# Will this change to a Trainium2 kernel pass its check?

The kernel runs 3 model parts in a row (opt350, modernb, gemma1b) on the 8 cores of one Trainium2 chip. It is written with Tile and Bass and kept as a source tree under src/, which a build step joins into one file. The check builds it, runs it in the instruction-level simulator with the race detector on, and compares the outputs with a reference. The source before the change passes.

## The change

~~~diff
--- a/src/common/colnorm.py
+++ b/src/common/colnorm.py
@@ -1,4 +1,6 @@
 from concourse import mybir
+from src.common.ahead import warm
+from src.common.power import power
 ALU = mybir.AluOpType
 Square = mybir.ActivationFunctionType.Square
 def sum_tiles(cx, bank, src, ready):
@@ -8,27 +10,13 @@
     for j in range(tiles):
         last = pe.eng.matmul(bank, lhsT=cx.ones[:], rhs=src[:, j, :], start=j == 0, stop=j == tiles - 1)
     return pe.tick(last)
-def sum_down(cx, cell, src, ones, ready):
-    pe = cx.pe
-    pe.see(*ready)
-    tiles = src.shape[1]
-    for j in range(tiles):
-        last = pe.eng.matmul(cell, lhsT=src[:, j, :], rhs=ones[:, 0:1], start=j == 0, stop=j == tiles - 1)
-    return pe.tick(last)
-def spread_power(cx, t, n, cell, wide, count, eps, ready):
-    pe, dve, pool = cx.pe, cx.dve, cx.pool
-    dve.see(*ready)
-    pool.see(dve.tick(dve.eng.tensor_scalar(t.ms[0:n, :], cell, 1.0 / count, eps, op0=ALU.mult, op1=ALU.add)))
-    dve.see(pool.tick(pool.eng.tensor_tensor(t.rstd[0:n, :], t.ms[0:n, :], cx.mhalf[0:n, 0:1], ALU.pow)))
-    mark = dve.tick(dve.eng.tensor_scalar_mul(t.diag[0:n, 0:n], cx.ident32[0:n, 0:n], t.rstd[0:n, 0:1]))
-    pe.see(mark)
-    return pe.tick(pe.eng.matmul(wide, lhsT=cx.ones32[0:n, :], rhs=t.diag[0:n, 0:n], start=True, stop=True))
 def norm_tiles(cx, t, out, v, gain, eps, bank, ready):
     act, dve = cx.act, cx.dve
     tiles, n = v.shape[1], v.shape[2]
     act.see(*ready)
     rounded = act.tick(act.eng.copy(t.vb[:], v))
     mark = sum_tiles(cx, bank[:, 0:n], t.vb[:], [rounded])
+    warm(cx, 2, cx.ring.peek(cx.pe))
     dve.see(rounded)
     dve.do(dve.eng.tensor_copy(t.c[:], v))
     dve.see(mark)
@@ -38,9 +26,8 @@
     squared = act.tick(act.eng.activation(t.sqb[:], t.c[:], Square))
     dve.see(c)
     dve.tick(dve.eng.tensor_tensor(t.cg[:], t.c[:], gain.unsqueeze(2).to_broadcast([128, tiles, n]), ALU.mult))
-    mark = sum_down(cx, bank[0:n, n:n + 1], t.sqb[:], cx.ones, [squared])
-    wide = bank[:, 2 * n:3 * n]
-    mark = spread_power(cx, t, n, bank[0:n, n:n + 1], wide, 128 * tiles, eps, [mark])
-    dve.see(mark)
-    return dve.tick(dve.eng.tensor_tensor(out, t.cg[:], wide.unsqueeze(1).to_broadcast([128, tiles, n]), ALU.mult))
+    mark = sum_tiles(cx, bank[:, n:2 * n], t.sqb[:], [squared])
+    warm(cx, 2, cx.ring.peek(cx.pe))
+    dve.see(power(cx, t.wide[:], bank[:, n:2 * n], 1.0 / (128 * tiles), eps, [mark]), dve.last())
+    return dve.tick(dve.eng.tensor_tensor(out, t.cg[:], t.wide[:].unsqueeze(1).to_broadcast([128, tiles, n]), ALU.mult))
 
--- a/src/common/consts.py
+++ b/src/common/consts.py
@@ -2,6 +2,7 @@
 from src.common.arena import BF, F32
 ALU = mybir.AluOpType
 OUT = -(2.0 ** 100)
+EPSILONS = (1e-5, 1e-6, 0.0)
 def place_consts(cx):
     m = cx.mem
     cx.ident = m.place("ident", "const", 0, [128, 128])
@@ -12,8 +13,8 @@
     cx.vrows = m.place("vrows", "const", 1664, [128, 128])
     cx.vcols = m.place("vcols", "const", 1920, [128, 128], F32)
     cx.spare = m.place("spare", "const", 7424, [1, 16], F32)
-    cx.mhalf = m.place("mhalf", "const", 9760, [128, 48], F32)
-    return [cx.ident, cx.ones, cx.ident32, cx.ones32, cx.odd, cx.vrows, cx.mhalf]
+    cx.mhalf = m.place("mhalf", "const", 9760, [128, 1], F32)
+    cx.eps = {eps: m.place(f"eps{i}", "const", 9792 + 32 * i, [128, 1], F32) for i, eps in enumerate(EPSILONS)}
 def diagonal(cx, t, rows, cols, step=1, first=0):
     pool = cx.pool
     pool.do(pool.eng.memset(t[:], 0.0))
@@ -25,6 +26,8 @@
     cx.marks["ident"] = diagonal(cx, cx.ident, 128, 128)
     cx.marks["ones"] = pool.tick(pool.eng.memset(cx.ones[:], 1.0))
     pool.tick(pool.eng.memset(cx.mhalf[:], -0.5))
+    for eps in EPSILONS:
+        cx.marks["eps"] = pool.tick(pool.eng.memset(cx.eps[eps][:], eps))
     cx.marks["odd"] = diagonal(cx, cx.odd, 96, 48, step=2, first=1)
 def build_consts32(cx):
     pool = cx.pool
--- a/src/common/exchange.py
+++ b/src/common/exchange.py
@@ -67,7 +67,7 @@
         here, read = cc.sems
         for arm in cx.tc.SwitchCoreId(POOL, n=512):
             me = arm.logical % 8
-            targets = [d for d in (1, 2, -1, -2) if 0 <= me - d < 8]
+            targets = [d for d in (2, 1, -1, -2) if 0 <= me - d < 8]
             far = [d for d in targets if (me - d) // 4 != me // 4]
             near = [d for d in targets if d not in far]
             for i, d in enumerate([*near[:2], *far, *near[2:]]):
--- a/src/common/norm.py
+++ b/src/common/norm.py
@@ -1,4 +1,5 @@
 from concourse import mybir
+from src.common.power import power
 ALU = mybir.AluOpType
 Identity = mybir.ActivationFunctionType.Identity
 class Stats:
@@ -9,16 +10,18 @@
         self.rows, m = rows, 6 * chunks
         self.pair, self.mean, self.var = s[:, m:m + 2], s[:, m:m + 1], s[:, m + 1:m + 2]
         self.rstd, self.off = s[:, m + 2:m + 3], s[:, m + 3:m + 4]
-def row_stats(cx, st, parts, eps):
-    dve, pool = cx.dve, cx.pool
+def row_stats(cx, st, parts, eps, off=False):
+    dve = cx.dve
     for c, (src, mark) in enumerate(parts):
         dve.see(mark)
         dve.tick(dve.eng.bn_stats(st.word[c], src))
     dve.see(dve.last())
-    dve.do(dve.eng.bn_aggr(st.pair, st.words))
-    pool.see(dve.tick(dve.eng.tensor_scalar_add(st.var, st.var, eps)))
-    rstd = pool.do(pool.eng.tensor_tensor(st.rstd, st.var, cx.mhalf[0:st.rows, 0:1], ALU.pow))
-    return rstd, pool.tick(pool.eng.tensor_scalar(st.off, st.mean, st.rstd, -1.0, op0=ALU.mult, op1=ALU.mult))
+    mark = dve.tick(dve.eng.bn_aggr(st.pair, st.words))
+    rstd = power(cx, st.rstd, st.var, 1.0, eps, [mark])
+    if not off:
+        return rstd, None
+    dve.see(rstd)
+    return rstd, dve.tick(dve.eng.tensor_scalar(st.off, st.mean, st.rstd, -1.0, op0=ALU.mult, op1=ALU.mult))
 def scale_rows(lane, cx, out, src, st, ready):
     lane.see(*ready)
     if lane is cx.act:
--- /dev/null
+++ b/src/common/power.py
@@ -0,0 +1,9 @@
+from concourse import mybir
+Ln = mybir.ActivationFunctionType.Ln
+Exp = mybir.ActivationFunctionType.Exp
+def power(cx, out, src, scale, eps, ready):
+    act = cx.act
+    act.see(cx.marks["eps"], *ready)
+    act.do(act.eng.activation(out, src, Ln, bias=cx.eps[eps][0:out.shape[0], :], scale=scale))
+    return act.tick(act.eng.activation(out, out, Exp, scale=-0.5))
+
--- a/src/common/rings.py
+++ b/src/common/rings.py
@@ -9,10 +9,12 @@
         self.turn = i + 1
         pe.see(*self.credit[i])
         return i, self.duos[i]
-    def peek(self, pe):
+    def next(self, pe):
         i = self.turn % len(self.duos)
         pe.see(*self.credit[i])
-        return self.duos[i]
+        return i, self.duos[i]
+    def peek(self, pe):
+        return self.next(pe)[1]
     def give(self, i, *marks):
         self.credit[i] = marks
 class Side:
--- a/src/gemma1b/cache.py
+++ b/src/gemma1b/cache.py
@@ -5,10 +5,10 @@
 ALU = mybir.AluOpType
 X = mybir.AxisListType.X
 TURNS = [(s, f, b) for s in range(OWN) for f in (0, 1) for b in range(BLK)]
-def turn_keys(cx, t, *lanes):
+def turn_keys(cx, t, *lanes, stay=False):
     pe, ring = cx.pe, cx.ring
     out = t.kT[:].rearrange("p s f b c -> p (s f b c)")
-    r, duo = ring.take(pe)
+    r, duo = ring.next(pe) if stay else ring.take(pe)
     ends = []
     for half, lane in enumerate(lanes):
         lo = t.turned_keys
--- a/src/gemma1b/heads.py
+++ b/src/gemma1b/heads.py
@@ -1,20 +1,15 @@
 from concourse import mybir
 from src.common.consts import column
 from src.common.matmul import standing
+from src.common.power import power
 from src.gemma1b.config import BLK, D, E, EPS, OWN, TOK
 ALU = mybir.AluOpType
 X = mybir.AxisListType.X
 Square = mybir.ActivationFunctionType.Square
 N = 6 * TOK
-def weights(cx, t):
-    pool = cx.pool
-    for i, (v, qk) in enumerate(((0.0, 1.0 / E), (1.0 / D, EPS / D), (EPS, EPS * EPS))):
-        pool.do(pool.eng.memset(t.parts6[0:N, i:i + 1], qk))
-        pool.do(pool.eng.memset(t.parts6[0:TOK, i:i + 1], v))
-    return pool.last()
 def project(cx, t, w, y1T, ready):
     pe, dve, ring = cx.pe, cx.dve, cx.ring
-    dve.see(t.weighted, *ready)
+    dve.see(*ready)
     gain = lambda lo, hi: t.gain[:, 0, lo:hi].unsqueeze(2).to_broadcast([128, hi - lo, TOK])
     dve.tick(dve.eng.tensor_tensor(t.xq[:, 0:6, :], y1T[:], gain(0, 6), ALU.mult))
     pe.see(dve.tick(dve.eng.tensor_tensor(t.xq[:, 6:9, :], y1T[:, 0:3, :], gain(6, 9), ALU.mult)))
@@ -27,56 +22,50 @@
     dve.tick(dve.eng.tensor_tensor(t.xsq[:, 0:6, :], y1T[:], y1T[:], ALU.mult))
     dve.do(dve.eng.tensor_tensor(t.xsq[:, 6:9, :], y1T[:, 0:3, :], y1T[:, 0:3, :], ALU.mult))
     dve.do(dve.eng.tensor_reduce(t.xsum[:], t.xsq[:].rearrange("p j c -> p c j"), X, ALU.add))
-    summed = dve.tick(dve.eng.tensor_copy(t.xsum6[:], t.xsum[:].unsqueeze(1).to_broadcast([128, 6, TOK])))
+    for heads, scale in ((slice(0, 1), 1.0), (slice(1, 6), EPS)):
+        n = heads.stop - heads.start
+        summed = dve.tick(dve.eng.tensor_scalar(t.xsum6[:, heads], t.xsum[:].unsqueeze(1).to_broadcast([128, n, TOK]), scale / D,
+                                                scale * EPS / 128, op0=ALU.mult, op1=ALU.add))
     return r, duo, full, summed
 def heads(cx, t, y1T, projected):
-    pe, act, dve, pool, ring = cx.pe, cx.act, cx.dve, cx.pool, cx.ring
+    pe, act, dve, ring = cx.pe, cx.act, cx.dve, cx.ring
     r, duo, full, summed = projected
     raw = duo[:, 0:2 * N].rearrange("p (h f c) -> p h f c", h=6, f=2)
+    s, cells = ring.take(pe)
+    pe.see(summed)
+    pe.eng.matmul(cells[:, 0:N], lhsT=cx.ones32[:], rhs=t.xsum6[:].rearrange("p h c -> p (h c)"), start=True, stop=False)
     act.see(full)
-    squared = act.tick(act.eng.activation(t.sq6[:], raw, Square))
+    squared = act.tick(act.eng.activation(t.sq6[:], raw[:, 1:6], Square, scale=E ** -0.5))
     by_core = lambda x: x.rearrange("p a (r c) -> p a r c", r=8)
     x = t.pack[:, :, 24:36].rearrange("p r (j c) -> p j r c", j=6)
-    read = act.tick(act.eng.copy(t.vraw[:], raw[:, 0]))
+    dve.see(squared)
+    with cx.nc.allow_low_precision(reason="only the result of the sum is bf16"):
+        part = dve.tick(dve.eng.tensor_reduce(t.part6[:], t.sq6[:].rearrange("p h f c -> p h c f"), X, ALU.add))
+    pe.see(part)
+    sums = pe.tick(pe.eng.matmul(cells[:, TOK:N], lhsT=cx.ones[:], rhs=t.part6[:].rearrange("p h c -> p (h c)"), start=False,
+                                 stop=True))
+    factor = power(cx, t.wide6[:].rearrange("p h c -> p (h c)"), cells[:, 0:N], 1.0, 0.0, [sums])
     copied = act.tick(act.eng.copy(x, by_core(y1T[:])))
-    s, cells = ring.take(pe)
-    pe.see(summed)
-    dve.see(pe.tick(pe.eng.matmul(cells[0:N, 0:1], lhsT=t.xsum6[:].rearrange("p h c -> p (h c)"), rhs=cx.ones32[:, 0:1],
-                                  start=True, stop=True)))
-    dve.tick(dve.eng.tensor_scalar(t.ms6[:], cells[0:N, 0:1], t.parts6[0:N, 1:2], t.parts6[0:N, 2:3], op0=ALU.mult, op1=ALU.add))
-    dve.see(squared)
-    part = dve.tick(dve.eng.tensor_reduce(t.part6[:], t.sq6[:].rearrange("p h f c -> p h c f"), X, ALU.add))
-    dve.see(read)
-    qk = raw[:, 1:6]
     gain = t.gqk[:].unsqueeze(3).to_broadcast([128, 5, 2, TOK])
-    dve.do(dve.eng.tensor_tensor(t.qk[:], qk, gain, ALU.mult))
-    pe.see(part)
-    sums = pe.tick(pe.eng.matmul(cells[0:N, 512:513], lhsT=t.part6[:].rearrange("p h c -> p (h c)"), rhs=cx.ones32[:, 0:1],
-                                 start=True, stop=True))
-    dve.see(sums)
-    pool.see(dve.tick(dve.eng.tensor_scalar(t.ms6[:], cells[0:N, 512:513], t.parts6[0:N, 0:1], t.ms6[:], op0=ALU.mult, op1=ALU.add)))
-    factor = pool.tick(pool.eng.tensor_tensor(t.rstd6[:], t.ms6[:], cx.mhalf[0:N, 0:1], ALU.pow))
+    dve.do(dve.eng.tensor_tensor(t.qk[:], raw[:, 1:6], gain, ALU.mult))
     dve.do(dve.eng.tensor_scalar_mul(t.turn[:], t.qk[:], column(cx, "gemma1b_sin")))
     cos = column(cx, "gemma1b_cos")
     dve.tick(dve.eng.scalar_tensor_tensor(t.turned[:, :, 0, :], t.qk[:, :, 0, :], cos, t.turn[:, :, 1, :],
                                           op0=ALU.mult, op1=ALU.subtract))
     dve.tick(dve.eng.scalar_tensor_tensor(t.turned[:, :, 1, :], t.qk[:, :, 1, :], cos, t.turn[:, :, 0, :],
                                           op0=ALU.mult, op1=ALU.add))
-    dve.see(factor)
-    pe.see(dve.tick(dve.eng.tensor_scalar_mul(t.diag6[:], cx.ident32[0:N, 0:N], t.rstd6[:, 0:1])))
-    dve.see(pe.tick(pe.eng.matmul(cells[:, 0:N], lhsT=cx.ones32[0:N, :], rhs=t.diag6[:], start=True, stop=True)))
-    wide = by_core(cells[:, 0:N].rearrange("p (h c) -> p h c", h=6))
+    dve.see(factor, dve.last())
+    wide = by_core(t.wide6[:])
     for f in (0, 1):
         out = t.pack[:, :, 8 * f:8 * f + 8].rearrange("p r (h c) -> p h r c", h=4)
         dve.tick(dve.eng.tensor_tensor(out, by_core(t.turned[:, 0:4, f, :]), wide[:, 1:5], ALU.mult))
     last = []
-    dve.see(copied)
-    for at, src, h in ((16, t.turned[:, 4, :, :], 5), (20, t.vraw, 0)):
+    for at, src, h in ((16, t.turned[:, 4, :, :], 5), (20, raw[:, 0], 0)):
         out = t.pack[:, :, at:at + 4].rearrange("p r (f c) -> p f r c", f=2)
-        factor = wide[:, h].unsqueeze(1).to_broadcast([128, 2, 8, OWN])
-        last.append(dve.tick(dve.eng.tensor_tensor(out, by_core(src[:]), factor, ALU.mult)))
-    ring.give(r, last[1], copied)
-    ring.give(s, last[1])
+        scale = wide[:, h].unsqueeze(1).to_broadcast([128, 2, 8, OWN])
+        last.append(dve.tick(dve.eng.tensor_tensor(out, by_core(src), scale, ALU.mult)))
+    ring.give(r, last[1], squared)
+    ring.give(s, factor)
     return last[1], copied
 def new_value(cx, t, v, ready):
     pe, act, ring = cx.pe, cx.act, cx.ring
--- a/src/gemma1b/layer.py
+++ b/src/gemma1b/layer.py
@@ -7,11 +7,9 @@
 from src.gemma1b.finish import finish, residual
 from src.gemma1b.heads import heads, new_value
 from src.gemma1b.heads import project as project_tokens
-from src.gemma1b.heads import weights as factor_weights
 from src.gemma1b.mlp import choose, down, hidden, shares
 from src.gemma1b.project import project
 from src.modernb import plan as modernb_plan
-Exp = mybir.ActivationFunctionType.Exp
 Gelu = mybir.ActivationFunctionType.Gelu_apprx_tanh
 def begin(cx, g):
     plan.load_gain(cx, g)
@@ -23,7 +21,7 @@
 def turn_waiting(cx, g):
     cache.turn_keys(cx, g, cx.dve)
 def turn_norming(cx, g):
-    for _ in range(4):
+    for _ in range(2):
         cache.turn_keys(cx, g, cx.act, cx.act)
 def key_weights(cx, g, m, t, sent):
     modernb_plan.load(cx, m, 3, [sent])
@@ -36,28 +34,28 @@
     modernb_plan.load(cx, m, 4, [sent])
     plan.mlp_load(cx, g, "wgate", [], OTHERS, WITH_MODERNB)
     g.w.update(cx.stream.run(plan.projections(cx, g, ("wk", "wq")), after=[t.down_free], who=ZERO))
+def turn_rest(cx, g, m):
+    for _ in range(2):
+        cache.turn_keys(cx, g, cx.dve, cx.act, stay=True)
     values(cx, g, 0, g.keys_turned)
     g.w["wo"] = cx.stream.load(*plan.rows(cx, "w_o", g.wo[:]), after=[m.kv_used])
 WITH_MODERNB = 2
 AHEAD = 5
 def mlp_weights(cx, g, m):
-    for who in (ZERO, OTHERS):
-        plan.mlp_load(cx, g, "wup", [m.up_free], who)
+    plan.mlp_load(cx, g, "wup", [m.up_free], OTHERS)
     plan.mlp_load(cx, g, "wdown", [m.picked], OTHERS, 0, AHEAD)
 def small(cx, g):
     cache.clear_new(cx, g)
-    g.weighted = factor_weights(cx, g)
     cache.gains(cx, g)
 def tokens(cx, g, m):
     with section(cx, "gemma1b_tokens"):
         cx.pe.see(*g.w["wgate"])
         projected = project_tokens(cx, g, g.w, m.y1T, [m.picked])
         marks = heads(cx, g, m.y1T, projected)
-        for name in ("wgate", "wdown"):
+        for name in ("wgate", "wup", "wdown"):
             plan.mlp_load(cx, g, name, [marks[0]], ZERO)
 def attention(cx, g):
     with section(cx, "gemma1b_attention"):
-        load_table(cx, Exp)
         q = g.got[:, 0:16].rearrange("p (f h c) -> p f h c", f=2, h=4)
         k, v = (g.got[:, at:at + 4].rearrange("p (f c) -> p f c", f=2) for at in (16, 20))
         x = g.got[:, 24:36].rearrange("p (j c) -> p j c", j=6)
@@ -67,8 +65,8 @@
         value = new_value(cx, g, v, [])
         shifted = att.peak(cx, g, duo, full)
         mix = att.weigh(cx, g, r, duo, shifted, [value, *g.values])
+        plan.mlp_load(cx, g, "wdown", [project(cx, g, g.w, [mix])], OTHERS, AHEAD, 8)
         load_table(cx, Gelu)
-        plan.mlp_load(cx, g, "wdown", [project(cx, g, g.w, [mix])], OTHERS, AHEAD, 8)
         choose(cx, g)
         warm(cx, 12, cx.ring.peek(cx.pe))
 def feed(cx, g):
--- a/src/gemma1b/plan.py
+++ b/src/gemma1b/plan.py
@@ -36,12 +36,9 @@
     t.xsq = small("xsq", [128, KT, TOK])
     t.xsum = small("xsum", [128, TOK])
     t.xsum6 = small("xsum6", [128, 6, TOK])
-    t.part6 = small("part6", [128, 6, TOK])
-    t.parts6 = small("parts6", [96, 3])
-    t.ms6 = small("ms6", [96, 1])
-    t.rstd6 = small("rstd6", [96, 1])
-    t.diag6 = small("diag6", [96, 96])
-    t.sq6 = small("sq6", [128, 6, 2, TOK])
+    t.part6 = small("part6", [128, 5, TOK], bf)
+    t.wide6 = small("wide6", [128, 6, TOK])
+    t.sq6 = small("sq6", [128, 5, 2, TOK])
     t.gain = small("gain", [128, 4, KT])
     t.gqk = small("gqk", [128, 5, 2])
     t.tail = small("tail", [1, 128], bf)
@@ -49,9 +46,7 @@
     t.xg1 = small("xg1", [128, KT, OWN])
     t.sq = small("sq", [128, KT, OWN])
     t.part2 = small("part2", [128, OWN], bf)
-    t.ms2 = small("ms2", [128, OWN])
     t.rstd2 = small("rstd2", [128, OWN])
-    t.vraw = small("vraw", [128, 2, TOK])
     t.qk = small("qk", [128, 5, 2, TOK])
     t.turn = small("turn", [128, 5, 2, TOK])
     t.turned = small("turned", [128, 5, 2, TOK])
--- a/src/gemma1b/rms.py
+++ b/src/gemma1b/rms.py
@@ -1,5 +1,5 @@
 from concourse import mybir
-from src.common.colnorm import spread_power
+from src.common.power import power
 from src.gemma1b.config import EPS
 ALU = mybir.AluOpType
 X = mybir.AxisListType.X
@@ -10,15 +10,10 @@
     with cx.nc.allow_low_precision(reason="only the result of the sum may be bf16"):
         return dve.tick(dve.eng.tensor_reduce(part, folded, X, ALU.add))
 def inverse_rms(cx, t, part, n, count, bank, mark):
-    pe, dve, pool = cx.pe, cx.dve, cx.pool
+    pe = cx.pe
     pe.see(mark)
-    if n > 2:
-        full = pe.tick(pe.eng.matmul(bank[0:n, 0:1], lhsT=part, rhs=cx.ones32[:, 0:1], start=True, stop=True))
-        return bank[:, 32:32 + n], spread_power(cx, t, n, bank[0:n, 0:1], bank[:, 32:32 + n], count, EPS, [full])
     full = pe.tick(pe.eng.matmul(bank[:, 0:n], lhsT=cx.ones[:], rhs=part, start=True, stop=True))
-    dve.see(full)
-    pool.see(dve.tick(dve.eng.tensor_scalar(t.ms2[:, 0:n], bank[:, 0:n], 1.0 / count, EPS, op0=ALU.mult, op1=ALU.add)))
-    return t.rstd2[:, 0:n], pool.tick(pool.eng.tensor_tensor(t.rstd2[:, 0:n], t.ms2[:, 0:n], cx.mhalf[:, 0:n], ALU.pow))
+    return t.rstd2[:, 0:n], power(cx, t.rstd2[:, 0:n], bank[:, 0:n], 1.0 / count, EPS, [full])
 def by_gain(cx, out, src, gain, ready=()):
     dve = cx.dve
     dve.see(*ready)
--- a/src/modernb/layer.py
+++ b/src/modernb/layer.py
@@ -1,13 +1,14 @@
 from concourse import mybir
 from src.common.consts import N_FIRST, N_ROWS, turn_vectors
 from src.common.section import section
-from src.common.ahead import load_table, shift_chunks
+from src.common.ahead import load_table
 from src.modernb import bands, mlp, plan, qkv, scores, window
 from src.modernb.enter import enter
 from src.modernb.mix import mix
 from src.modernb.probs import close_probs, open_probs
 from src.modernb.project import add_heads, open_sum, second_norm
 Gelu = mybir.ActivationFunctionType.Gelu_apprx_tanh
+Ln = mybir.ActivationFunctionType.Ln
 def tables(cx, m):
     m.tables = bands.load_turns(cx, m)
 def begin(cx, m):
@@ -41,12 +42,12 @@
     with section(cx, "modernb_queries", by_lanes=[m.qT]):
         m.q_mark = qkv.queries(cx, m, m.w)
         loads(m.q_used)
-def windows(cx, m, acc):
+def windows(cx, m, acc, meanwhile):
     with section(cx, "modernb_windows", by_lanes=[m.win, m.pT]):
         m.pad = cx.pool.tick(cx.pool.eng.memset(m.pT[:, 1152:1216], 0.0))
         m.opened = scores.open_scores(cx, m, [])
         open_sum(cx, m, acc, [])
-        shift_chunks(cx, 72)
+        meanwhile()
         window.cut(cx, cx.act, m, 6, 6, [0])
         keys = [window.cut(cx, cx.dve, m, 0, 6, [0, 2, 3]), window.cut(cx, cx.act, m, 0, 6, [1, 4])]
         m.kv_free = [keys, window.cut(cx, cx.act, m, 6, 6, [1, 2, 3, 4])]
@@ -61,13 +62,14 @@
         v.append(window.values(cx, m, 1, duo, []))
         cx.ring.give(r, v[1])
         p = close_probs(cx, m, probs, aug)
-        load_table(cx, Gelu)
         m.heads_free = add_heads(cx, m, m.w, acc, mix(cx, m, [*p, *v, m.pad]))
         m.h2_mark = second_norm(cx, m, acc, m.heads_free)
+        load_table(cx, Gelu)
 def feed(cx, m, acc, first, loads):
     with section(cx, "modernb_mlp"):
         first()
         hid = mlp.gate_up(cx, m, m.w, [m.h2_mark])
+        load_table(cx, Ln)
         m.up_free = cx.pe.last()
         m.picked = mlp.down(cx, m, m.w, acc, hid)
         loads()
--- a/src/modernb/plan.py
+++ b/src/modernb/plan.py
@@ -48,9 +48,7 @@
     t.cg = m.place("m_cg", "act", 3840, [128, KT, OWN], F32)
     t.vb = m.place("m_vb", "act", 2112, [128, KT, OWN])
     t.sqb = m.place("m_sqb", "act", 2688, [128, KT, OWN])
-    t.ms = m.place("m_ms", "act", 27328, [OWN, 1], F32)
-    t.rstd = m.place("m_rstd", "act", 27360, [OWN, 1], F32)
-    t.diag = m.place("m_diag", "act", 27392, [OWN, OWN], F32)
+    t.wide = m.place("m_wide", "act", 27392, [128, OWN], F32)
     t.h2T = m.place("m_h2T", "act", 28576, [128, KT, OWN])
     t.gelu = m.place("m_gelu", "act", 27712, [128, HT, OWN])
     t.hidT = m.place("m_hidT", "act", 0, [128, HT, OWN])
--- a/src/opt350/layer.py
+++ b/src/opt350/layer.py
@@ -69,9 +69,9 @@
         loads(early)
         waiting()
         marks = add_peers(cx, t, acc)
+        second_norm(cx, t, acc, marks)
         norming()
         warm(cx, 8)
-        second_norm(cx, t, acc, marks)
 def rest(cx, t):
     norm_rest(cx, t)
 
--- a/src/opt350/project.py
+++ b/src/opt350/project.py
@@ -32,7 +32,7 @@
 def first_norm(cx, t, acc, marks, duo):
     st = Stats(cx.stat, OWN, 2)
     halves = [acc[0:OWN, 0:512], acc[0:OWN, 512:1024]]
-    rstd, off = row_stats(cx, st, list(zip(halves, marks)), EPS)
+    rstd, off = row_stats(cx, st, list(zip(halves, marks)), EPS, off=True)
     a = scale_rows(cx.act, cx, t.xn[:, 0:512], halves[0], st, [off])
     b = scale_rows(cx.dve, cx, t.xn[:, 512:1024], halves[1], st, [rstd])
     t.scaled = (a, b)
--- a/src/schedule.py
+++ b/src/schedule.py
@@ -60,7 +60,7 @@
         modernb.keys(cx, m, t.y0, t.y0_marks, lambda: opt.rest(cx, t))
     modernb.queries(cx, m, lambda sent: gemma.attention_weights(cx, g, m, t, sent))
     with exchange.long(cx, [y0_slots, y1_slots]) as rows:
-        modernb.windows(cx, m, acc)
+        modernb.windows(cx, m, acc, lambda: gemma.turn_rest(cx, g, m))
         rows.send(0, t.y0[:])
     modernb.attention(cx, m, acc)
     with exchange.gather(cx, g.x2all[:].rearrange("p r j c -> p r (j c)"), g.x2[:].rearrange("p j c -> p (j c)"),
~~~

## Review

The diff replaces mhalf of 48 columns at 9760 by one column and three eps tiles at 9792 onward, removes tiles, and adds m_wide at 27392 in the act arena. Question: who calls inverse_rms, turn_keys and peek and uses mhalf in src/gemma1b?

~~~text
$ grep -rnE '"const"|"act", [0-9]|mhalf|inverse_rms|turn_keys|peek\(|row_stats|turned_keys|keys_turned|shift_chunks|load_table|rstd2' src/gemma1b
src/gemma1b/layer.py:3:from src.common.ahead import load_table, warm
src/gemma1b/layer.py:24:    cache.turn_keys(cx, g, cx.dve)
src/gemma1b/layer.py:27:        cache.turn_keys(cx, g, cx.act, cx.act)
src/gemma1b/layer.py:39:    values(cx, g, 0, g.keys_turned)
src/gemma1b/layer.py:60:        load_table(cx, Exp)
src/gemma1b/layer.py:66:        r, duo, full = att.scores(cx, g, q, k, g.keys_turned)
src/gemma1b/layer.py:70:        load_table(cx, Gelu)
src/gemma1b/layer.py:73:        warm(cx, 12, cx.ring.peek(cx.pe))
src/gemma1b/mlp.py:21:    return pool.tick(pool.eng.tensor_tensor(t.rstd4[:], t.ms4[:], cx.mhalf[:, 0:1], ALU.pow))
src/gemma1b/project.py:4:from src.gemma1b.rms import by_gain, inverse_rms
src/gemma1b/project.py:19:    rstd, mark = inverse_rms(cx, t, t.part2[:], OWN, D, duo[:, 512:1024], mark)
src/gemma1b/rms.py:12:def inverse_rms(cx, t, part, n, count, bank, mark):
src/gemma1b/rms.py:21:    return t.rstd2[:, 0:n], pool.tick(pool.eng.tensor_tensor(t.rstd2[:, 0:n], t.ms2[:, 0:n], cx.mhalf[:, 0:n], ALU.pow))
src/gemma1b/plan.py:9:    t = SimpleNamespace(w={}, turned_keys=0, keys_turned=[], staged={}, values=[])
src/gemma1b/plan.py:22:    t.gain4 = m.place("g_gain4", "const", 2432, [128, OUT4])
src/gemma1b/plan.py:53:    t.rstd2 = small("rstd2", [128, OWN])
src/gemma1b/cache.py:8:def turn_keys(cx, t, *lanes):
src/gemma1b/cache.py:14:        lo = t.turned_keys
src/gemma1b/cache.py:16:        t.turned_keys += len(blocks)
src/gemma1b/cache.py:25:    t.keys_turned += ends
src/gemma1b/heads.py:58:    factor = pool.tick(pool.eng.tensor_tensor(t.rstd6[:], t.ms6[:], cx.mhalf[0:N, 0:1], ALU.pow))
~~~

The same diff hunks in src/common/consts.py and src/modernb/plan.py place cells in the const and act arenas. Question: which const tiles of opt350 and modernb lie near 9760 to 9888?

~~~text
$ grep -rnE 'place\(.*"(const|act)"' src
src/opt350/plan.py:17:    t.qT = m.place("o_qT", "act", 0, [128, TOK])
src/opt350/plan.py:18:    t.kT = m.place("o_kT", "act", 1536, [128, TOK])
src/opt350/plan.py:19:    t.v = m.place("o_v", "act", 3072, [128, BLK, 2, 65])
src/opt350/plan.py:20:    t.pT = m.place("o_pT", "act", 4672, [128, 2, 2688])
src/opt350/plan.py:21:    t.peak = m.place("o_peak", "act", 15424, [128, 16], F32)
src/opt350/plan.py:22:    t.shift = m.place("o_shift", "act", 15488, [128, BLK, 128])
src/opt350/plan.py:23:    t.aug = m.place("o_aug", "act", 17024, [128, TOK])
src/opt350/plan.py:24:    t.mix = m.place("o_mix", "act", 18560, [128, BLK, 2, 64])
src/opt350/plan.py:25:    t.rsum = m.place("o_rsum", "act", 20096, [128, BLK, 2], F32)
src/opt350/plan.py:26:    t.mixT = m.place("o_mixT", "act", 20160, [128, TOK])
src/opt350/plan.py:27:    t.mask_s = m.place("o_mask_s", "act", 28 * K, [128, 2, 128])
src/opt350/plan.py:28:    t.mask_t = m.place("o_mask_t", "act", 28 * K + 512, [128, 2, 128])
src/opt350/plan.py:29:    t.pick = m.place("o_pick", "act", 29 * K, [128, 2, 128])
src/opt350/plan.py:30:    t.gm = m.place("o_gm", "const", 3072, [OWN + 1, 2, D])
src/opt350/plan.py:32:    t.heads = m.place("o_heads", "act", 21696, [128, KT, OWN])
src/opt350/plan.py:34:    t.xn = m.place("o_xn", "act", 0, [OWN, D])
src/opt350/plan.py:35:    t.x1T = m.place("o_x1T", "act", 2 * K, [128, KT, OWN])
src/opt350/plan.py:36:    t.x1P = m.place("o_x1P", "act", 3584, [128, 3, KT, OWN])
src/opt350/plan.py:37:    t.hidT = m.place("o_hidT", "act", 8448, [128, HT, 4 * OWN])
src/opt350/plan.py:38:    t.x1g = m.place("o_x1g", "act", 8448, [128, 5, OWN], F32)
src/opt350/plan.py:40:    t.part_out = [[m.place(f"o_part_out{h}{d}", "act", 17408 + 768 * (3 * h + d), [128, 4, OWN]) for d in range(3)]
src/opt350/plan.py:42:    t.part_in = [[m.place(f"o_part_in{h}{d}", "act", 23552 + 768 * (3 * h + d), [128, 4, OWN]) for d in range(3)]
src/opt350/plan.py:44:    t.tmp = m.place("o_tmp", "act", 3584, [OWN, D], F32)
src/gemma1b/plan.py:22:    t.gain4 = m.place("g_gain4", "const", 2432, [128, OUT4])
src/gemma1b/plan.py:29:        out = m.place(f"g_{name}", "act", at, shape, dtype)
src/modernb/layer.py:16:    m.edge = cx.mem.place("m_edge", "act", 30 * 1024, [128, 512])
src/modernb/plan.py:15:    t.mask = m.place("m_mask", "const", 7488, [128, WIN])
src/modernb/plan.py:16:    t.maskT = m.place("m_maskT", "const", 7840, [HALF, 2, OWN])
src/modernb/plan.py:17:    t.sel = m.place("m_sel", "const", 8032, [12, KT, HALF])
src/modernb/plan.py:18:    t.cosT = m.place("m_cosT", "const", 9088, [128, OWN], F32)
src/modernb/plan.py:19:    t.sinT = m.place("m_sinT", "const", 9280, [128, OWN], F32)
src/modernb/plan.py:20:    t.rot = m.place("m_rot", "const", 9472, [128, 128])
src/modernb/plan.py:21:    t.sign = m.place("m_sign", "const", 9728, [128, 1], F32)
src/modernb/plan.py:22:    t.kv = [m.place(f"m_kv{i}", "act", 17408 + 1280 * i, [128, 2 * KT, (EDGE, OWN, OWN, EDGE)[i]]) for i in range(4)]
src/modernb/plan.py:23:    t.first = m.place("m_first", "act", 15360, [128, 2 * KT, EDGE])
src/modernb/plan.py:24:    t.last = m.place("m_last", "act", 15872, [128, 2 * KT, EDGE])
src/modernb/plan.py:25:    t.h = m.place("m_h", "act", 0, [96, D])
src/modernb/plan.py:26:    t.hT = m.place("m_hT", "act", 1536, [128, KT, OWN])
src/modernb/plan.py:27:    t.kb = m.place("m_kb", "act", 2112, [128, KT, OWN])
src/modernb/plan.py:28:    t.k1 = m.place("m_k1", "act", 2688, [128, KT, OWN], F32)
(81 lines in all)
~~~

The first two greps showed project.py:19 and mlp.py:21 as callers, the const tiles of modernb end with m_sign at 9728, and eps tiles follow mhalf at 9792. Tiles of other arenas stay unread. place_consts loses its return list. Question: who uses that list, and who takes duos from the ring?

~~~text
$ grep -rnE 'place_consts|build_consts|\.marks\[|\.marks =|load_table|shift_chunks|sum_down|norm_tiles|row_stats|\.peek\(|\.take\(pe|\.take\(cx|warm\(' src
src/opt350/layer.py:1:from src.common.consts import FIRST_VECTORS, LATER_VECTORS, build_consts, load_vectors
src/opt350/layer.py:20:    build_consts(cx)
src/opt350/layer.py:30:    t.open = cx.ring.take(cx.pe)
src/opt350/layer.py:32:    warm(cx, 5, cx.ring.peek(cx.pe))
src/opt350/layer.py:35:    warm(cx, 2, cx.ring.take(cx.pe, spare)[1])
src/opt350/layer.py:37:    warm(cx, 4, cx.duos[spare])
src/opt350/layer.py:43:        warm(cx, 9, cx.side.take(cx.pe))
src/opt350/layer.py:45:        s, duo = cx.ring.take(cx.pe)
src/opt350/layer.py:47:        warm(cx, 5, cx.ring.peek(cx.pe))
src/opt350/layer.py:73:        warm(cx, 8)
src/opt350/probs.py:13:        _, duo = ring.take(pe, r)
src/opt350/project.py:3:from src.common.norm import Stats, row_stats, scale_rows
src/opt350/project.py:15:    add_row(cx, t, acc, 0, [w["rows0"], cx.marks["ones"]])
src/opt350/project.py:35:    rstd, off = row_stats(cx, st, list(zip(halves, marks)), EPS)
src/opt350/attention.py:11:    warm(cx, 3, cx.duos[1])
src/opt350/attention.py:13:    warm(cx, 4, cx.duos[1])
src/opt350/attention.py:14:    cx.marks["vcols"] = turn_vectors(cx, t.vec, cx.side.duo, 0, N_FIRST)
src/opt350/attention.py:15:    cx.side.credit = [cx.marks["vcols"]]
src/opt350/attention.py:54:    _, duo = cx.ring.take(cx.pe, 0)
src/opt350/attention.py:60:    warm(cx, 3, cx.ring.take(cx.pe, 1)[1])
src/opt350/ffn.py:14:    r, duo = ring.take(pe)
src/opt350/ffn.py:33:            r, duo = ring.take(pe)
src/opt350/ffn.py:61:        r, duo = ring.take(pe)
src/opt350/scores.py:14:    _, duo = ring.take(pe, r)
src/opt350/second_norm.py:1:from src.common.norm import Stats, affine_rows, row_stats
src/opt350/second_norm.py:5:    r, spare = cx.ring.take(pe)
src/opt350/second_norm.py:6:    for i, duo, lane in ((0, spare, cx.act), (1, cx.side.take(pe), cx.dve)):
src/opt350/second_norm.py:22:    rstd, _ = row_stats(cx, st, list(zip(halves, marks)), EPS)
src/opt350/qkv.py:8:    _, duo = ring.take(pe, i)
src/opt350/qkv.py:12:        pe.see(t.loaded[f"x{b}"], cx.marks["ident"])
src/opt350/qkv.py:26:    _, duo = ring.take(pe, i)
src/opt350/qkv.py:33:        lane.see(pe.tick(last), cx.marks["vcols"])
src/opt350/qkv.py:41:    _, duo = ring.take(pe, i)
src/gemma1b/layer.py:3:from src.common.ahead import load_table, warm
src/gemma1b/layer.py:60:        load_table(cx, Exp)
src/gemma1b/layer.py:70:        load_table(cx, Gelu)
src/gemma1b/layer.py:73:        warm(cx, 12, cx.ring.peek(cx.pe))
src/gemma1b/mlp.py:39:    r, duo = ring.take(pe)
src/gemma1b/mlp.py:40:    s, side = ring.take(pe)
src/gemma1b/mlp.py:69:    r, duo = ring.take(pe)
(93 lines in all)
~~~

The list was cut at 40 lines, so the callers of place_consts and modernb's ring takers remain unshown. project.py:19 hands inverse_rms the bank slice 512 to 1024 of a duo. Question: in src/gemma1b/project.py, how do the writers and readers around inverse_rms wait on each other?

~~~text
$ grep -rnE . src/gemma1b/project.py
1:from concourse import mybir
2:from src.common.matmul import standing
3:from src.gemma1b.config import D, KT, OWN
4:from src.gemma1b.rms import by_gain, inverse_rms
5:ALU = mybir.AluOpType
6:X = mybir.AxisListType.X
7:Square = mybir.ActivationFunctionType.Square
8:def project(cx, t, w, ready):
9:    pe, act, dve, ring = cx.pe, cx.act, cx.dve, cx.ring
10:    pe.see(w["wo"], *ready)
11:    r, duo = ring.take(pe)
12:    act.see(standing(cx, duo, t.wo, t.mixT, KT, OWN))
13:    y = duo[:, 0:KT * OWN].rearrange("p (j c) -> p j c", j=KT)
14:    squared = act.tick(act.eng.activation(t.sq[:], y, Square))
15:    dve.see(squared)
16:    with cx.nc.allow_low_precision(reason="only the result of the sum is bf16"):
17:        mark = dve.tick(dve.eng.tensor_reduce(t.part2[:], t.sq[:].rearrange("p j c -> p c j"), X, ALU.add))
18:    by_gain(cx, t.xg1[:], y, t.gain[:, 1, :])
19:    rstd, mark = inverse_rms(cx, t, t.part2[:], OWN, D, duo[:, 512:1024], mark)
20:    dve.see(mark)
21:    wide = rstd.unsqueeze(1).to_broadcast([128, KT, OWN])
22:    dve.do(dve.eng.tensor_tensor(t.y[:], t.xg1[:], wide, ALU.mult))
23:    mark = dve.tick(dve.eng.tensor_tensor(t.x2[:], t.y[:], t.x[:], ALU.add))
24:    ring.give(r, mark)
25:    return mark
~~~

In project.py, line 18 runs by_gain into t.xg1 after the reduction's mark was made at 17, and line 22 reads t.xg1 after seeing the mark of inverse_rms. The removed code had a Vector Engine tensor_scalar between them, which the Pool waited on. Question: with do or with tick does by_gain in src/gemma1b/rms.py issue, and what does it return?

~~~text
$ cat -n src/gemma1b/rms.py | sed -n '1,30p'
1	from concourse import mybir
2	from src.common.colnorm import spread_power
3	from src.gemma1b.config import EPS
4	ALU = mybir.AluOpType
5	X = mybir.AxisListType.X
6	def sum_squares(cx, src, sq, folded, part, ready):
7	    dve = cx.dve
8	    dve.see(*ready)
9	    dve.do(dve.eng.tensor_tensor(sq, src, src, ALU.mult))
10	    with cx.nc.allow_low_precision(reason="only the result of the sum may be bf16"):
11	        return dve.tick(dve.eng.tensor_reduce(part, folded, X, ALU.add))
12	def inverse_rms(cx, t, part, n, count, bank, mark):
13	    pe, dve, pool = cx.pe, cx.dve, cx.pool
14	    pe.see(mark)
15	    if n > 2:
16	        full = pe.tick(pe.eng.matmul(bank[0:n, 0:1], lhsT=part, rhs=cx.ones32[:, 0:1], start=True, stop=True))
17	        return bank[:, 32:32 + n], spread_power(cx, t, n, bank[0:n, 0:1], bank[:, 32:32 + n], count, EPS, [full])
18	    full = pe.tick(pe.eng.matmul(bank[:, 0:n], lhsT=cx.ones[:], rhs=part, start=True, stop=True))
19	    dve.see(full)
20	    pool.see(dve.tick(dve.eng.tensor_scalar(t.ms2[:, 0:n], bank[:, 0:n], 1.0 / count, EPS, op0=ALU.mult, op1=ALU.add)))
21	    return t.rstd2[:, 0:n], pool.tick(pool.eng.tensor_tensor(t.rstd2[:, 0:n], t.ms2[:, 0:n], cx.mhalf[:, 0:n], ALU.pow))
22	def by_gain(cx, out, src, gain, ready=()):
23	    dve = cx.dve
24	    dve.see(*ready)
25	    c = out.shape[-1]
26	    return dve.tick(dve.eng.tensor_tensor(out, src, gain.unsqueeze(2).to_broadcast([*gain.shape, c]), ALU.mult))
~~~

The diff uses dve.do, dve.tick, dve.see and dve.last on one lane, and adds dve.last() after power in colnorm.py and heads.py but not in project.py. Question: where in src are the lane methods do, tick, see and last defined?

~~~text
$ grep -rnE 'def (do|tick|see|last|drain)\(' src
src/gemma1b/layer.py:78:def last(cx, g):
src/common/lanes.py:7:    def tick(self, inst):
src/common/lanes.py:11:    def last(self):
src/common/lanes.py:13:    def see(self, *marks):
src/common/lanes.py:22:    def do(self, inst):
~~~

by_gain at rms.py:26 issues with tick and its mark is dropped at project.py:18. The lane methods lie in src/common/lanes.py, lines 7 to 22. Question: does tick leave its instruction unawaited on its own engine, does do wait, and does see skip marks already seen or marks of its own lane?

~~~text
$ cat -n src/common/lanes.py | sed -n '1,40p'
1	class Lane:
2	    def __init__(self, tc, engine, name):
3	        self.eng = engine
4	        self.sem = tc.alloc_semaphore(name)
5	        self.n = 0
6	        self.seen = {}
7	    def tick(self, inst):
8	        inst.then_inc(self.sem, 1)
9	        self.n += 1
10	        return (self.sem, self.n)
11	    def last(self):
12	        return (self.sem, self.n)
13	    def see(self, *marks):
14	        for mark in marks:
15	            if isinstance(mark, list):
16	                self.see(*mark)
17	                continue
18	            sem, count = mark
19	            if count > self.seen.get(sem.num, 0):
20	                self.eng.wait_ge(sem, count)
21	                self.seen[sem.num] = count
22	    def do(self, inst):
23	        mark = self.tick(inst)
24	        self.see(mark)
25	        return mark
~~~

lanes.py:7-25 shows tick increments without waiting, do waits for its own mark, and see waits for the named count. So the by_gain write of t.xg1 (rms.py:26) has no own-lane wait before the read at project.py:22 once the intermediate tensor_scalar goes. Question: do the docs count two instructions of one engine as ordered without a semaphore?

~~~text
$ grep -rnE '[Ss]ame[- ]engine|same queue|in-order|in order|pipelin|back-to-back' docs
(library or docs, not printed)
~~~

docs/trainium-docs/engines/02-vector-engine.md:325 warns that the drain alone does not protect a read after write on one engine. It reports stale reads for two measured patterns of consecutive Vector instructions on trn2, in the default relaxed ordering mode and with no semaphore between them; a semaphore, one Vector instruction in between, or strict ordering each removed them. After the change, by_gain and the read of t.xg1 are consecutive Vector instructions, so the wait between them matters. Next hazard, from turn_keys with stay=True: can the next duo still be held? Question: where does src/modernb/scores.py take and give duos?

~~~text
$ grep -rnE 'ring\.|side\.|duos\[|def |opened' src/modernb/scores.py
6:def open_scores(cx, t, ready):
9:    taken = [ring.take(pe), ring.take(pe)]
17:def close_scores(cx, t, opened, ready):
19:    taken, banks = opened
34:    ring.give(taken[0][0], tops[1])
35:    ring.give(taken[1][0], tops[2])
36:def lower(cx, t):
41:def shift(cx, t, duo, ready):
~~~

The same hazard needs the other side, the user of the peeked duo. Question: in src/gemma1b/cache.py, what waits do the transposes and copies of turn_keys see, and which marks does it give back?

~~~text
$ cat -n src/gemma1b/cache.py | sed -n '1,60p'
1	from concourse import mybir
2	from src.common.consts import OUT, ROW, columns
3	from src.common.rings import as_bf16
4	from src.gemma1b.config import BLK, OWN
5	ALU = mybir.AluOpType
6	X = mybir.AxisListType.X
7	TURNS = [(s, f, b) for s in range(OWN) for f in (0, 1) for b in range(BLK)]
8	def turn_keys(cx, t, *lanes):
9	    pe, ring = cx.pe, cx.ring
10	    out = t.kT[:].rearrange("p s f b c -> p (s f b c)")
11	    r, duo = ring.take(pe)
12	    ends = []
13	    for half, lane in enumerate(lanes):
14	        lo = t.turned_keys
15	        blocks = TURNS[lo:lo + 8]
16	        t.turned_keys += len(blocks)
17	        bank = as_bf16(duo)[:, half * 1024:half * 1024 + 128 * len(blocks)]
18	        for i, (s, f, b) in enumerate(blocks):
19	            pe.see(t.staged[s])
20	            last = pe.eng.transpose(bank[:, i * 128:(i + 1) * 128], t.kst[s][:, b, f * 128:(f + 1) * 128], cx.ident[:])
21	        lane.see(pe.tick(last))
22	        cut = out[:, lo * 128:(lo + len(blocks)) * 128]
23	        ends.append(lane.tick(lane.eng.copy(cut, bank) if lane is cx.act else lane.eng.tensor_copy(cut, bank)))
24	    ring.give(r, *ends)
25	    t.keys_turned += ends
26	def clear_new(cx, t):
27	    pool = cx.pool
28	    t.cleared = pool.do(pool.eng.memset(t.sum8[:], 0.0))
29	    for tile in (t.xg, t.part4, t.high, t.low, t.parts):
30	        pool.do(pool.eng.memset(tile[:], 0.0))
31	    pool.do(pool.eng.memset(t.tail[:, 1:128], OUT))
32	    pool.do(pool.eng.memset(t.tail[:, 0:1], 0.0))
33	def clear_values(cx, t, ready):
34	    pool = cx.pool
35	    pool.see(*ready)
36	    for s in range(OWN):
37	        pool.do(pool.eng.memset(t.v[:, s, BLK, :], 0.0))
38	def gains(cx, t):
39	    dve = cx.dve
40	    dve.see(t.gain_in)
41	    dve.tick(dve.eng.tensor_scalar_add(t.gain4[:], t.gain4[:], 1.0))
42	    dve.see(t.cleared)
43	    with cx.nc.allow_low_precision(reason="a single one and zeros"):
44	        dve.tick(dve.eng.tensor_reduce(t.sum8[:, 0:16], cx.ident[:].rearrange("p (r c) -> p c r", c=16), X, ALU.add))
45	    dve.tick(dve.eng.tensor_reduce(t.sum4[:], cx.ident32[:].rearrange("p (b q) -> p q b", q=32), X, ALU.add))
46	    at = ROW["gemma1b_g_a"][0]
47	    dve.tick(dve.eng.tensor_scalar_add(t.gain[:].rearrange("p n j -> p (n j)"), cx.vcols[:, at:at + 36], 1.0))
48	    for h in range(5):
49	        dve.tick(dve.eng.tensor_copy(t.gqk[:, h, :], columns(cx, "gemma1b_g_qn" if h < 4 else "gemma1b_g_kn")))
~~~

The const hazard is open: place_consts loses its return list. Question: who in src calls place_consts, and does any line use what it returns?

~~~text
$ grep -rnE 'place_consts|shared_consts|Ring\(|Side\(' src
src/schedule.py:3:from src.common.consts import build_consts32, place_consts
src/schedule.py:22:    cx.side = Side(cx.duos[3])
src/schedule.py:24:    place_consts(cx)
src/common/core.py:19:        self.ring = DuoRing(self.duos[:3])
src/common/consts.py:5:def place_consts(cx):
~~~

schedule.py:24 calls place_consts and drops the result, closing that hazard; core.py:19 makes a ring of three duos; scores.py:9 takes two, given back at 34-35. cache.py:14-25 gives the third after the copies. Question: in what order does src/schedule.py run the windows and attention, and which duo is acc?

~~~text
$ cat -n src/schedule.py | sed -n '14,80p'
14	    tile = cx.nc.dram_tensor(name, [8 * rows, width], BF)
15	    return tile, [tile[r * rows:(r + 1) * rows, :] for r in range(1, 8)]
16	def store(cx, out, own, tile, rows):
17	    cx.nc.sync.dma_start(out=out[0:rows, :], in_=own[:])
18	    cx.nc.sync.dma_start(out=out[rows:8 * rows, :], in_=tile[rows:8 * rows, :], cond=cx.sp.pid == 0, max_dma_last_dim=4096)
19	def run(tc, ins, outs):
20	    nc = tc.nc
21	    cx = Core(tc, ins, outs)
22	    cx.side = Side(cx.duos[3])
23	    cx.stat = cx.mem.place("stat", "const", 7168, [128, 64], F32)
24	    place_consts(cx)
25	    t, m, g = opt_plan.place(cx), modernb_plan.place(cx), gemma_plan.place(cx)
26	    y0_in, y0_slots = gathered(cx, "y0_in", 96, 1024)
27	    y1_in, y1_slots = gathered(cx, "y1_in", 48, 768)
28	    acc = cx.duos[3]
29	    flat = lambda x: x[:, :, :].rearrange("p a c -> p (a c)")
30	    with exchange.alltoall(cx, t.heads[:], t.mixT[:], "R p (S c) -> S p R c") as heads:
31	        with section(cx, "opt350_heads"):
32	            opt.begin(cx, t, lambda: modernb.tables(cx, m))
33	            modernb.begin(cx, m)
34	            build_consts32(cx)
35	            gemma.begin(cx, g)
36	            opt.heads(cx, t)
37	        heads.send()
38	        heads.finish()
39	    tokens = [[flat(t.x1P[:, d, 4 * h:4 * h + 4, :]) for d in range(3)] for h in (0, 1)]
40	    sums = [[flat(x) for x in half] for half in t.part_in]
41	    with exchange.four(cx, tokens[0] + tokens[1] + sums[0] + sums[1], 2) as peers:
42	        modernb.constants(cx, m, lambda: opt.open_project(cx, t), lambda spare: opt.spread_gains(cx, t, spare), lambda sent: (
43	            t.w.update(cx.stream.run(opt_plan.down_loads(cx, t, 1), [sent])), modernb.weights(cx, m, 1, [])))
44	        opt.project(cx, t)
45	        for h in (0, 1):
46	            peers.send(tokens[h], [flat(t.x1T[:, 4 * h:4 * h + 4, :])] * 3)
47	        opt.up_own(cx, t, lambda sent: (gemma.keys(cx, g, 0, [sent, t.east_free]), gemma.keys(cx, g, 1, [t.wo_free]),
48	                                        modernb.weights(cx, m, 2, [])))
49	        opt.peers(cx, t, lambda: gemma.clear(cx, g, t))
50	        peers.send(sums[0], [flat(x) for x in t.part_out[0]])
51	        opt.peers_rest(cx, t)
52	        peers.send(sums[1], [flat(x) for x in t.part_out[1]])
53	        modernb.slots(cx, m)
54	    pieces = lambda x: [flat(x[:, 6 * h:6 * h + 6, :]) for h in (0, 1)]
55	    links = {-2: ([flat(m.kv[0])], [flat(m.last)]), -1: (pieces(m.kv[1]), pieces(m.mine)),
56	             1: (pieces(m.kv[2]), pieces(m.mine)), 2: ([flat(m.kv[3])], [flat(m.first)])}
57	    with exchange.neighbours(cx, links):
58	        opt.down_own(cx, t, lambda sent: gemma.key_weights(cx, g, m, t, sent), lambda: gemma.turn_waiting(cx, g),
59	                     lambda: gemma.turn_norming(cx, g))
60	        modernb.keys(cx, m, t.y0, t.y0_marks, lambda: opt.rest(cx, t))
61	    modernb.queries(cx, m, lambda sent: gemma.attention_weights(cx, g, m, t, sent))
62	    with exchange.long(cx, [y0_slots, y1_slots]) as rows:
63	        modernb.windows(cx, m, acc)
64	        rows.send(0, t.y0[:])
65	    modernb.attention(cx, m, acc)
66	    with exchange.gather(cx, g.x2all[:].rearrange("p r j c -> p r (j c)"), g.x2[:].rearrange("p j c -> p (j c)"),
67	                         "R p c -> S p R c") as x2:
68	        modernb.feed(cx, m, acc, lambda: gemma.small(cx, g), lambda: gemma.mlp_weights(cx, g, m))
69	    with exchange.from_zero(cx, g.got[:], [g.pack[:, r, :] for r in range(8)]):
70	        gemma.tokens(cx, g, m)
71	    modernb.out(cx, m, acc)
72	    gemma.attention(cx, g)
73	    x2.send()
74	    rows.send(1, m.y1[:])
75	    x2.finish()
76	    quarter = [slice(288 * q, 288 * q + 288) for q in range(4)]
77	    with exchange.to_zero(cx, [[g.parts[16 * r:16 * r + 16, cut] for cut in quarter] for r in range(1, 8)],
78	                          [g.part_out[32 * q:32 * q + 16, :] for q in range(4)], rows):
79	        gemma.feed(cx, g)
80	    store(cx, outs[0], t.y0, y0_in, 96)
~~~

schedule.py:28 shows acc is duos[3], outside the ring of three; line 63 runs the windows before attention at 65 and gemma attention at 72. What else may hold the third duo was not read. The weightiest hazard is t.xg1 at project.py:18-22. Question: does the check report that unwaited read?

## Verdict

1. The change moves the power of inverse_rms from Vector and Pool to the Scalar Engine. project.py:18-22 stays as it is: by_gain writes t.xg1, and line 22 reads it, both on the Vector Engine.
2. Before: rms.py:19-21 issued a Vector tensor_scalar after by_gain. The Pool waited for its tick, a later count of the same semaphore as by_gain's tick (rms.py:26), and project.py:20 waited for the Pool. The write of t.xg1 was complete before the read.
3. Now: the part2 mark of project.py:17 precedes by_gain. The Tensor Engine waits for it, the Scalar Engine for the Tensor Engine, and project.py:20 for the Scalar Engine. No link contains by_gain's tick. In lanes.py:7-25 tick does not wait and see waits just for the named count. colnorm.py and heads.py gained dve.last(); project.py did not. This read of t.xg1 is unordered.
4. Constants: schedule.py:24 drops the list of place_consts; mhalf covers 9760 to 9764, and the eps tiles start at 9792, after m_sign at 9728. mlp.py:21 reads one mhalf column. No fault seen there.
5. stay=True: core.py:19 has three ring duos, scores.py:9 takes two, acc is duos[3] (schedule.py:28). Whether another holder keeps the third was not read; open, weighed lower.
6. Also open: act placement of m_wide, the moved second_norm, the wup load and the reordered exchange targets. Step 3 weighs most: a data race on t.xg1.

Forecast: data race.

## The check

~~~text
tile_stack_opt350_modernb_gemma1b.py: 50 modules, 2341 lines
E   concourse.bass_interp.WorkerRaceCondition: Worker process crashed during simulation: 1 (exit code 1), 2 (exit code 1), 3 (exit code 1), 4 (exit code 1), 5 (exit code 1), 6 (exit code 1), 7 (exit code 1), 8 (exit code 1)
E   Worker 1 raised bass_rust.RaceCondition: Single-core race (core 0)
E   READ(timed_kernel/g_xg1_223) without proper synchronization with prior op WRITE(timed_kernel/g_xg1_223) which is DVE instruction #153, but this READ is only synchronized with DVE instructions through #152.
E   Prior Instruction I-10663 : DVE TensorTensor out=[dt.float32@timed_kernel/g_xg1_223_set:[[18, 128], [1, 18]]] in=[dt.float32@duo2_set:[[1024, 128], [1, 18]], dt.float32@timed_kernel/g_gain_219_set+9:[[36, 128], [1, 9], [0, 2]]] op=AluOpType.mult  update:S[dve]++1 layer=timed_kernel
E   Current Instruction I-10671 : DVE TensorTensor wait:S[act]>=97 out=[dt.float32@timed_kernel/g_y_237_set:[[18, 128], [1, 18]]] in=[dt.float32@timed_kernel/g_xg1_223_set:[[18, 128], [1, 18]], dt.float32@timed_kernel/g_rstd2_226_set:[[2, 128], [0, 9], [1, 2]]] op=AluOpType.mult  update:S[dve]++1 layer=timed_kernel
E   Prior WRITE AP: PhysicalAccessPattern(ap=[[18, 128], [1, 18]], offset=0, dtype=dt.float32, dynamic_ap_info=None, memref='timed_kernel/g_xg1_223', memsetref='timed_kernel/g_xg1_223_set', shape_register=None, bass_ap=None)
E   Current READ AP: PhysicalAccessPattern(ap=[[18, 128], [1, 18]], offset=0, dtype=dt.float32, dynamic_ap_info=None, memref='timed_kernel/g_xg1_223', memsetref='timed_kernel/g_xg1_223_set', shape_register=None, bass_ap=None)
E   Shadow view of prior WRITE:2151
E   Shadow view of current READ:2151
E   Prior Instruction Traceback:
E     File "test_sim_stack_opt350_modernb_gemma1b.py", line 1161, in test_tile_stack_opt350_modernb_gemma1b
E       _rtest()
E     File "test_sim_stack_opt350_modernb_gemma1b.py", line 867, in test_tile_stack_opt350_modernb_gemma1b
E       _ret = tile_stack_opt350_modernb_gemma1b_kernel(tc, ins, outs)
E     File "src/main.py:8, in tile_stack_opt350_modernb_gemma1b_kernel
E       schedule__run(tc, ins, outs)
E     File "src/schedule.py:72, in schedule__run
E       gemma1b_layer__attention(cx, g)
E     File "src/gemma1b/layer.py:68, in gemma1b_layer__attention
E       gemma1b_plan__mlp_load(cx, g, "wdown", [gemma1b_project__project(cx, g, g.w, [mix])], common_stream__OTHERS, gemma1b_layer__AHEAD, 8)
E     File "src/gemma1b/project.py:18, in gemma1b_project__project
E       gemma1b_rms__by_gain(cx, t.xg1[:], y, t.gain[:, 1, :])
E     File "src/gemma1b/rms.py:21, in gemma1b_rms__by_gain
E       return dve.tick(dve.eng.tensor_tensor(out, src, gain.unsqueeze(2).to_broadcast([*gain.shape, c]), gemma1b_rms__ALU.mult))
E   Current Instruction Traceback:
E     File "test_sim_stack_opt350_modernb_gemma1b.py", line 1161, in test_tile_stack_opt350_modernb_gemma1b
E       _rtest()
E     File "test_sim_stack_opt350_modernb_gemma1b.py", line 867, in test_tile_stack_opt350_modernb_gemma1b
E       _ret = tile_stack_opt350_modernb_gemma1b_kernel(tc, ins, outs)
E     File "src/main.py:8, in tile_stack_opt350_modernb_gemma1b_kernel
E       schedule__run(tc, ins, outs)
E     File "src/schedule.py:72, in schedule__run
E       gemma1b_layer__attention(cx, g)
E     File "src/gemma1b/layer.py:68, in gemma1b_layer__attention
E       gemma1b_plan__mlp_load(cx, g, "wdown", [gemma1b_project__project(cx, g, g.w, [mix])], common_stream__OTHERS, gemma1b_layer__AHEAD, 8)
E     File "src/gemma1b/project.py:22, in gemma1b_project__project
E       dve.do(dve.eng.tensor_tensor(t.y[:], t.xg1[:], wide, gemma1b_project__ALU.mult))
E   caused by RuntimeError: in instruction I-10671: OpDebugInfo(OpDebugInfoData { op_name: None, tensorizer_id: None, filename: Some("tile_stack_opt350_modernb_gemma1b.py"), lineno: Some(773), bass_funcname: Some("gemma1b_project__project"), kernel_name: Some("test_tile_stack_opt350_modernb_gemma1b:timed_kernel"), 
E   (The other workers' errors are in this exception's `raised`, and on stderr.)
1 failed
~~~

## Finding the cause

The check does report that read: DVE instruction 153 writes g_xg1, and the read waits on the Scalar Engine's semaphore alone, synchronized through DVE 152. The two tracebacks name project.py:18 and project.py:22. Question: does adding the Vector Engine's own last mark to the wait of project.py:20 let the check pass, or does another fault stand behind it?

The race detector names the read of g_xg1 at src/gemma1b/project.py:22, synchronized with DVE instructions through 152, while its writer is DVE 153, the by_gain of project.py:18. The reduction of line 17 gives the mark that inverse_rms hands to the Tensor Engine; by_gain ticks after it. The change made inverse_rms return a Scalar Engine mark from power, in place of the Vector tensor_scalar and the Pool pow. The Pool used to wait for that tensor_scalar, whose count lay after by_gain's, so line 20 inherited the order. Now the wait at line 20 (S[act]>=97 in the message) covers the Vector Engine through line 17 alone. The wait lacks dve.last(), which the change did add in colnorm.py and heads.py.

~~~diff
--- a/src/gemma1b/project.py
+++ b/src/gemma1b/project.py
@@ -17,7 +17,7 @@
         mark = dve.tick(dve.eng.tensor_reduce(t.part2[:], t.sq[:].rearrange("p j c -> p c j"), X, ALU.add))
     by_gain(cx, t.xg1[:], y, t.gain[:, 1, :])
     rstd, mark = inverse_rms(cx, t, t.part2[:], OWN, D, duo[:, 512:1024], mark)
-    dve.see(mark)
+    dve.see(mark, dve.last())
     wide = rstd.unsqueeze(1).to_broadcast([128, KT, OWN])
     dve.do(dve.eng.tensor_tensor(t.y[:], t.xg1[:], wide, ALU.mult))
     mark = dve.tick(dve.eng.tensor_tensor(t.x2[:], t.y[:], t.x[:], ALU.add))
~~~

The race on g_xg1 should go away, since line 22 then waits for by_gain's own tick as well as for the Scalar Engine. The check likely passes; a further fault in the parts left open, such as the third ring duo or m_wide, is less likely.

~~~text
tile_stack_opt350_modernb_gemma1b.py: 50 modules, 2341 lines
Relative error of output 0 in the simulator: 3.932e-03
Relative error of output 1 in the simulator: 6.183e-03
Relative error of output 2 in the simulator: 8.894e-03
1 passed
~~~

## Why

In src/gemma1b/project.py, by_gain (line 18) writes t.xg1 on the Vector Engine after the mark of line 17 was made, and line 22 reads t.xg1 there. Before the change, inverse_rms issued a Vector tensor_scalar after by_gain; the Pool waited for its count, and line 20 waited for the Pool. The change made the returned mark one of the Scalar Engine, whose chain through the Tensor Engine reaches back to line 17. The race detector named the write as DVE 153 and the read as synchronized through DVE 152. With dve.last() added to the wait at line 20, and nothing else altered, the check passed. Here the read of t.xg1 failed where the awaited chain stopped short of by_gain's tick, and held where it covered that tick, directly or through a later Vector count.

Read before the verdict: src/gemma1b/rms.py:1-30, src/common/lanes.py:1-40, src/gemma1b/cache.py:1-60, src/schedule.py:14-80.
